# Will this change to a Trainium2 kernel pass its check?

The kernel runs 3 model parts in a row (switch, bloom560, glmedge) on the 8 cores of one Trainium2 chip. It is written with Tile and Bass and kept as a source tree under src/, which a build step joins into one file. The check builds it, runs it in the instruction-level simulator with the race detector on, and compares the outputs with a reference. The source before the change passes.

## The change

~~~diff
--- a/src/glmedge/mlp.py
+++ b/src/glmedge/mlp.py
@@ -52,6 +52,8 @@
     return ticks
 def down(k, hid):
     nc, a, pe = k.nc, k.a, k.pe
+    for n in range(2):
+        residual(k, n)
     for n, cols in enumerate(PIECES):
         out = a.bank(BANKS[n])[:, 0 : cols.stop - cols.start]
         for m in range(FT):
--- a/src/glmedge/sections.py
+++ b/src/glmedge/sections.py
@@ -6,7 +6,7 @@
 def feed(k):
     with section(
         k, "glm_mlp",
-        pe="ps w3g w3u x4n x4 hid3 wd3 ident",
+        pe="ps w3g w3u x4n x4 hid3 wd3 ident pick3 y1b_0 y1b_1",
         act="ps gate3 x4 zeros",
         dve="ps gate3 hid3",
     ):
@@ -23,7 +23,6 @@
     with section(k, "glm_sum", pe="ps same16 parts3_0 parts3_1 parts3_2 parts3_3 parts3_4 pick3 y1b_0 y1b_1", act="ps zeros", dve="ps"):
         touch(k, spare=6)
         for n in range(2):
-            mlp.residual(k, n)
             mlp.add_up(k, n)
         for n in range(2, 5):
             mlp.residual(k, n)
--- a/src/switch/attention.py
+++ b/src/switch/attention.py
@@ -12,7 +12,7 @@
         self.s, self.p, self.pt, self.nat, self.negm, self.rec, self.back = a.s1, a.p1, a.pt1, a.nat1, a.negm1, a.rec1, a.flip
         self.tokens, self.ones, self.ready = tokens, ones, ready
     def v(self, n):
-        self.v1[n] = qkv.values(self.k, n, qkv.project_v(self.k, n, self.tokens, range(4)), self.ones)
+        self.v1[n] = qkv.values(self.k, n, qkv.project_v(self.k, n, self.tokens, range(0 if n else 2, 4)), self.ones)
     def second_q(self):
         k = self.k
         tick = qkv.queries(k, 1, qkv.project(k, qkv.Q, 1, self.tokens), on_act=False)
--- a/src/switch/sections.py
+++ b/src/switch/sections.py
@@ -76,12 +76,13 @@
         for b in range(3):
             x.out(1, b)
         second_k = qkv.project(k, qkv.K, 1, x)
+        k.pool.wait(nc.tensor, got_w[qkv.V])
+        qkv.project_v(k, 0, x, range(2))
         k.pool.wait(nc.vector, first)
         own = qkv.own(k, 0, queries)
         keys.append(qkv.keys(k, 1, second_k, on_act=True))
         for ticket in got_b:
             nc.vector.wait_ge(*ticket)
-        k.pool.wait(nc.tensor, got_w[qkv.V])
         attention.Attention(k, x, ones, {0: [*keys, (k.dve, own)]}, late).run()
 def dispatch(k):
     a = k.a
~~~

## Review

The diff moves residual(k, 0) and residual(k, 1) from section glm_sum into down in src/glmedge/mlp.py, ahead of its loop. Starting from that hunk: which bank does residual write, and what do down and add_up do with the same banks, starts and waits?

~~~text
$ cat -n src/glmedge/mlp.py | sed -n '1,80p'
1	from src.common.arena import BF
2	from src.common.columns import eight
3	from src.common.kernel import ACTF, ALU
4	from src.common.order import finished
5	from src.glmedge.config import FT, KT, PIECES
6	BANKS = (2, 7, 3, 4, 5)
7	class Fold:
8	    def __init__(self, k, w):
9	        self.k, self.w, self.ticks = k, w, {}
10	    def multiply(self, tiles=range(KT), on_dve=False):
11	        k, s, v, w = self.k, self.k.nc.scalar, self.k.nc.vector, self.w
12	        for t in tiles:
13	            x, g = w[:, 0, t, :], eight(k.a, "glmedge_g_m", t)
14	            self.ticks[t] = (k.dve, k.dve(v.tensor_scalar_mul(x, x, g))) if on_dve else (k.act, k.act(s.activation(x, x, ACTF.Copy, scale=g)))
15	    def add(self, tiles=range(KT), done=0):
16	        k, v, w = self.k, self.k.nc.vector, self.w
17	        for t in tiles:
18	            if t >= done:
19	                counter, tick = self.ticks[t]
20	                counter.wait(v, tick)
21	            last = v.scalar_tensor_tensor(w[:, 0, t, :], w[:, 1, t, :], eight(k.a, "glmedge_g_m", t, 1), w[:, 0, t, :], op0=ALU.mult, op1=ALU.add)
22	        k.dve(last)
23	def turn(k):
24	    nc, a, act = k.nc, k.a, k.act
25	    ticks = []
26	    for half, bank in enumerate((5, 6)):
27	        out = a.bank(bank, dtype=BF)[:, 0:512]
28	        for t in range(4):
29	            last = nc.tensor.transpose(out[:, 128 * t : 128 * t + 128], a.x4n[:, 4 * half + t :: KT], a.ident[:])
30	        k.pe.wait(nc.scalar, k.pe(last))
31	        ticks.append(act(nc.scalar.copy(a.x4[:, 4 * half : 4 * half + 4, :], out.rearrange("p (k r) -> p k r", k=4))))
32	    return ticks
33	def gate_up(k, turned):
34	    nc, a, pe, v, s, dve, act = k.nc, k.a, k.pe, k.nc.vector, k.nc.scalar, k.dve, k.act
35	    hid = a.hid3[:].rearrange("p m t -> p (m t)")
36	    ticks = []
37	    for i, w in enumerate((a.w3g, a.w3u)):
38	        for first, n in ((0, 4), (4, 2)):
39	            for m in range(first, first + n):
40	                out = a.bank(3 + 2 * i + first // 4)[:, 128 * (m % 4) : 128 * (m % 4) + 128]
41	                for t in range(KT):
42	                    act.wait(nc.tensor, turned[i or t // 4])
43	                    last = nc.tensor.matmul(out, w[:, 0, t, m::FT], a.x4[:, t, :], start=t == 0, stop=t == KT - 1)
44	            tick = pe(last)
45	            pe.wait(v if i else s, tick)
46	            lo, hi = 128 * first, 128 * (first + n)
47	            if i == 0:
48	                gate = act(s.activation(a.gate3[:, lo:hi], a.bank(3 + first // 4)[:, 0 : hi - lo], ACTF.Silu))
49	            else:
50	                act.wait(v, gate)
51	                ticks.append(dve(v.tensor_tensor(hid[:, lo:hi], a.gate3[:, lo:hi], a.bank(5 + first // 4)[:, 0 : hi - lo], op=ALU.mult)))
52	    return ticks
53	def down(k, hid):
54	    nc, a, pe = k.nc, k.a, k.pe
55	    for n, cols in enumerate(PIECES):
56	        out = a.bank(BANKS[n])[:, 0 : cols.stop - cols.start]
57	        for m in range(FT):
58	            k.dve.wait(nc.tensor, hid[m // 4])
59	            last = nc.tensor.matmul(out, a.hid3[:, m, :], a.wd3[:, m, cols], start=m == 0, stop=m == FT - 1)
60	        eng, c, copy = (nc.scalar, k.act, nc.scalar.copy) if n % 2 else (nc.vector, k.dve, nc.vector.tensor_copy)
61	        pe.wait(eng, pe(last))
62	        c(copy(getattr(a, f"part3_{n}")[:], out), by=2)
63	        finished(k, c, f"part3_{n}", before=1)
64	def rows(n):
65	    return slice(32 * (n // 2), 32 * (n // 2) + 16)
66	def pieces(k):
67	    return [(getattr(k.a, f"y2_{n}")[rows(n), :], cols) for n, cols in enumerate(PIECES)]
68	def total(k, n):
69	    return k.a.bank(n % 2)[rows(n), 0 : PIECES[n].stop - PIECES[n].start]
70	def residual(k, n):
71	    cols, y1b = slice(PIECES[n].start % 1024, (PIECES[n].stop - 1) % 1024 + 1), (k.a.y1b_0, k.a.y1b_1)
72	    k.nc.tensor.matmul(total(k, n), k.a.pick3[0:32, :], y1b[cols.start // 512][0:32, cols.start % 512 : (cols.stop - 1) % 512 + 1], start=True, stop=False)
73	def add_up(k, n):
74	    nc, a = k.nc, k.a
75	    tick = k.pe(nc.tensor.matmul(total(k, n), a.same16[:], getattr(a, f"parts3_{n}")[:], start=False, stop=True))
76	    eng, c, copy = (nc.scalar, k.act, nc.scalar.copy) if n % 2 else (nc.vector, k.dve, nc.vector.tensor_copy)
77	    k.pe.wait(eng, tick)
78	    c(copy(getattr(a, f"y2_{n}")[rows(n), :], total(k, n)), by=2)
79	    finished(k, c, f"y2_{n}", before=1)
~~~

residual(k, 0) and residual(k, 1) start sums in banks 0 and 1 (src/glmedge/mlp.py:68-72), while down uses banks 2, 7, 3, 4, 5. Hazards: y1b or pick3 unwritten or already another tensor's; bank 0 or 1 still read or overwritten before add_up. From the src/glmedge/sections.py hunk: what surrounds feed and glm_sum, and which waits stand there?

~~~text
$ cat -n src/glmedge/sections.py | sed -n '1,60p'
1	from src.bloom560 import mlp as bloom_mlp
2	from src.bloom560.config import FT
3	from src.common.order import finished, section
4	from src.common.warm import touch
5	from src.glmedge import mlp
6	def feed(k):
7	    with section(
8	        k, "glm_mlp",
9	        pe="ps w3g w3u x4n x4 hid3 wd3 ident",
10	        act="ps gate3 x4 zeros",
11	        dve="ps gate3 hid3",
12	    ):
13	        touch(k, act="y2_1 y2_3", dve="y2_0 y2_2 y2_4", spare=None)
14	        finished(k, k.act, "y2_1", "y2_3")
15	        finished(k, k.dve, "y2_0", "y2_2", "y2_4")
16	        k.nc.scalar.preload_act_table_set("silu_and_others")
17	        turned = mlp.turn(k)
18	        bloom_mlp.down(k, 0, 1, range(10, FT))
19	        bloom_mlp.round_own(k, 1, bloom_mlp.add_partial(k, 1))
20	        finished(k, k.pe, "hid2", "pr_1", "wd2_2", "wd2_3")
21	        mlp.down(k, mlp.gate_up(k, turned))
22	def finish(k):
23	    with section(k, "glm_sum", pe="ps same16 parts3_0 parts3_1 parts3_2 parts3_3 parts3_4 pick3 y1b_0 y1b_1", act="ps zeros", dve="ps"):
24	        touch(k, spare=6)
25	        for n in range(2):
26	            mlp.residual(k, n)
27	            mlp.add_up(k, n)
28	        for n in range(2, 5):
29	            mlp.residual(k, n)
30	        for n in range(2, 5):
31	            mlp.add_up(k, n)
~~~

The earlier lines place the residual operands in y1b_0, y1b_1 and pick3 but do not show who writes them. From those names in the diff: where in src/ are they written and placed?

~~~text
$ grep -rnE 'y1b|pick3|glm_mlp|glm_sum|def section|def touch|spare=' src
src/bloom560/sections.py:10:from src.glmedge import mlp as glm_mlp
src/bloom560/sections.py:35:        pool="pick3 sum3",
src/bloom560/sections.py:83:        gate, up = glm_mlp.Fold(k, k.a.w3g), glm_mlp.Fold(k, k.a.w3u)
src/bloom560/sections.py:104:        up = glm_mlp.Fold(k, k.a.w3u)
src/bloom560/sections.py:121:        glm_mlp.Fold(k, k.a.w3u).add(range(2, 8), done=8)
src/bloom560/mlp.py:58:    k.dve(k.nc.vector.tensor_copy((k.a.y1b_0, k.a.y1b_1)[half][:], k.a.ps[:, lo:hi]), by=2)
src/bloom560/mlp.py:59:    finished(k, k.dve, f"y1b_{half}", before=1)
src/bloom560/plan.py:18:    **stack(A0 + 38_944, ("y1b_0", [512], BF), ("y1b_1", [512], BF), ("brow2", [2, 1024], BF), end=A0 + 45_088),
src/switch/sections.py:98:        touch(k, pe="wo1", act="sent", dve="h1", bank=6, spare=5)
src/switch/sections.py:122:        touch(k, pe="compact", act="hc relu1", dve="hid1", spare=5)
src/schedule.py:4:from src.glmedge import mlp as glm_mlp
src/schedule.py:11:    y0, y1 = Rows(k, [a.y0b], k.outs[0]), Rows(k, [a.y1b_0, a.y1b_1], k.outs[1])
src/schedule.py:12:    y2 = Blocks(k, glm_mlp.pieces(k), a.y2all, k.outs[2])
src/schedule.py:44:        parts = [(getattr(a, f"parts3_{n}")[:], getattr(a, f"part3_{n}")[:]) for n in range(len(glm_mlp.PIECES))]
src/common/warm.py:6:def touch(k, pe="", act="", dve="", bank=7, spare=6):
src/common/order.py:19:def section(k, name, **uses):
src/glmedge/sections.py:8:        k, "glm_mlp",
src/glmedge/sections.py:13:        touch(k, act="y2_1 y2_3", dve="y2_0 y2_2 y2_4", spare=None)
src/glmedge/sections.py:23:    with section(k, "glm_sum", pe="ps same16 parts3_0 parts3_1 parts3_2 parts3_3 parts3_4 pick3 y1b_0 y1b_1", act="ps zeros", dve="ps"):
src/glmedge/sections.py:24:        touch(k, spare=6)
src/glmedge/mlp.py:71:    cols, y1b = slice(PIECES[n].start % 1024, (PIECES[n].stop - 1) % 1024 + 1), (k.a.y1b_0, k.a.y1b_1)
src/glmedge/mlp.py:72:    k.nc.tensor.matmul(total(k, n), k.a.pick3[0:32, :], y1b[cols.start // 512][0:32, cols.start % 512 : (cols.stop - 1) % 512 + 1], start=True, stop=False)
src/glmedge/front.py:10:    g.memset(a.pick3[:], 0.0)
src/glmedge/front.py:12:    ramp(a.pick3[:], -2, -1)
src/glmedge/front.py:46:    touch(k, act="gate3 r3", dve="y1r z4", spare=None)
src/glmedge/plan.py:14:    **stack(A0 + 48_160, ("pick3", [16], BF), ("sum3", [64], BF)),
~~~

The grep shows y1b_0 and y1b_1 written by a vector copy out of ps with finished(before=1) at src/bloom560/mlp.py:58-59. glm_mlp itself calls round_own at src/glmedge/sections.py:19 before down. Around that writer: which columns of ps does it read, and does the tensor engine wait for it?

~~~text
$ cat -n src/bloom560/mlp.py | sed -n '1,62p'
1	from src.bloom560.config import FT, KT
2	from src.bloom560.outproj import HALVES
3	from src.common.columns import turned
4	from src.common.kernel import ACTF
5	from src.common.order import finished
6	BANKS = ((None, 2, 7, 3), (4, 5, 6, 3))
7	def up(k, side, ready=None):
8	    nc, a, pe, act, s = k.nc, k.a, k.pe, k.act, k.nc.scalar
9	    x, ticks = (a.h3t, a.h3p)[side], []
10	    for g, number in enumerate(BANKS[side]):
11	        first = number is None
12	        out = [a.bank(3 + m)[:, 0:128] if first else a.bank(number)[:, 128 * m : 128 * m + 128] for m in range(4)]
13	        if (side, g) == (0, 3):
14	            act.wait(nc.tensor, ticks[0])
15	        steps = [(m, t) for m in range(4) for t in range(KT)]
16	        for m, t in sorted(steps, key=lambda step: step[1]) if first else steps:
17	            if first:
18	                ready[t][0].wait(nc.tensor, ready[t][1])
19	            w = getattr(a, f"wu2_{t // 2}")
20	            last = nc.tensor.matmul(out[m], w[:, t % 2, 512 * g + m : 512 * g + 512 : 4], x[:, t, :], start=t == 0, stop=t == KT - 1)
21	        pe.wait(s, pe(last))
22	        for m in range(4):
23	            last = s.activation(a.hid2[:, FT * side + 4 * g + m, :], out[m], ACTF.Gelu_apprx_tanh, bias=turned(a, "bloom560_b_up", 4 * m + g))
24	        ticks.append(act(last))
25	    return ticks
26	def down(k, side, half, tiles, ticks=None, start=False, stop=False):
27	    nc, a, (lo, hi) = k.nc, k.a, HALVES[half]
28	    out = a.bank((2, 7)[half]) if side else a.ps[:, lo:hi]
29	    for m in tiles:
30	        if ticks:
31	            k.act.wait(nc.tensor, ticks[m // 4])
32	        w = getattr(a, f"wd2_{m // 4}")
33	        last = nc.tensor.matmul(out, a.hid2[:, FT * side + m, :], w[:, m % 4, lo:hi], start=start and m == 0, stop=stop and m == FT - 1, skip_group_check=not side)
34	    return k.pe(last)
35	def pick_rows(k, side, ticks=None):
36	    v, a, picked, cols = k.nc.vector, k.a, [], slice(16 * side, 16 * side + 16)
37	    for i, tick in enumerate(ticks or [0]):
38	        n = 4 if ticks else FT
39	        k.act.wait(v, tick)
40	        picked.append(k.dve(v.tensor_copy(a.hr2[:, n * i : n * i + n, cols], a.hid2[:, FT * side + n * i : FT * side + n * i + n, 1:32:2])))
41	    return picked
42	def rows_down(k, picked):
43	    nc, a, done = k.nc, k.a, []
44	    for half, (lo, hi) in enumerate(HALVES):
45	        for m in range(FT):
46	            k.dve.wait(nc.tensor, picked[m // 4])
47	            out, w = a.bank(4 + half)[32 * (m % 4) : 32 * (m % 4) + 32, :], getattr(a, f"wd2_{m // 4}")
48	            last = nc.tensor.matmul(out, a.hr2[:, m, :], w[:, m % 4, lo:hi], start=m < 4, stop=m >= FT - 4)
49	        done.append(k.pe(last))
50	    return done
51	def round_partial(k, half, tick):
52	    k.pe.wait(k.nc.vector, tick)
53	    k.dve(k.nc.vector.tensor_copy((k.a.pp_0, k.a.pp_1)[half][:], k.a.bank((2, 7)[half])), by=2)
54	    finished(k, k.dve, f"pp_{half}", before=1)
55	def round_own(k, half, tick):
56	    lo, hi = HALVES[half]
57	    k.pe.wait(k.nc.vector, tick)
58	    k.dve(k.nc.vector.tensor_copy((k.a.y1b_0, k.a.y1b_1)[half][:], k.a.ps[:, lo:hi]), by=2)
59	    finished(k, k.dve, f"y1b_{half}", before=1)
60	def add_partial(k, half):
61	    lo, hi = HALVES[half]
62	    return k.pe(k.nc.tensor.matmul(k.a.ps[:, lo:hi], k.a.ident[:], (k.a.pr_0, k.a.pr_1)[half][:], start=False, stop=True, skip_group_check=True))
~~~

The lines of src/glmedge/sections.py show touch with spare=6 in glm_sum and spare=None in glm_mlp, and section(...) with use lists, but not what either emits. From the grep hits src/common/order.py:19: what do section and finished wait on, and when?

~~~text
$ cat -n src/common/order.py | sed -n '1,80p'
1	from contextlib import contextmanager
2	class Counter:
3	    def __init__(self, tc, name, engine):
4	        self.sem, self.engine, self.n = tc.alloc_semaphore(name), engine, 0
5	        self.seen = {}
6	    def __call__(self, ins, by=1):
7	        ins.then_inc(self.sem, by)
8	        self.n += by
9	        return self.n
10	    def wait(self, engine, tick):
11	        if tick > self.seen.get(engine, 0):
12	            engine.wait_ge(self.sem, tick)
13	            self.seen[engine] = tick
14	    def reset(self):
15	        self.n, self.seen = 0, {}
16	def finished(k, counter, *names, before=0):
17	    k.early.setdefault((counter.sem, counter.n - before), []).extend(getattr(k.a, x)[:] for x in names)
18	@contextmanager
19	def section(k, name, **uses):
20	    counters = dict(pe=k.pe, act=k.act, dve=k.dve, pool=k.pool)
21	    for c in counters.values():
22	        c.reset()
23	    k.stream.reset()
24	    k.early, done = {}, {}
25	    with k.tc.tile_critical(name=name, done=done):
26	        yield
27	        for which, names in uses.items():
28	            c = counters[which]
29	            assert c.n, (name, which)
30	            done.setdefault((c.sem, c.n), []).extend(getattr(k.a, x)[:] for x in names.split())
31	        for key, tensors in (*k.early.items(), *k.stream.done.items()):
32	            done.setdefault(key, []).extend(tensors)
~~~

section and finished come from src/common/order.py; src/schedule.py:11 and 44 tie y1b and part3 to outputs and exchanges. From those grep hits: in which order do feed, finish and the sections between them run, and what may use ps banks 0 and 1 between glm_mlp and glm_sum?

~~~text
$ cat -n src/schedule.py | sed -n '1,75p'
1	from concourse import mybir
2	from src.bloom560 import sections as bloom
3	from src.common.exchange import Blocks, Rows, exchange, on_rank0, relay
4	from src.glmedge import mlp as glm_mlp
5	from src.glmedge import sections as glm
6	from src.switch import sections as switch
7	from src.switch.fallback import fallback, read_flag
8	HEADS, ROWS = "R p S t -> S p R t", "R (S j) a f -> S (R j) a f"
9	def run(k):
10	    a = k.a
11	    y0, y1 = Rows(k, [a.y0b], k.outs[0]), Rows(k, [a.y1b_0, a.y1b_1], k.outs[1])
12	    y2 = Blocks(k, glm_mlp.pieces(k), a.y2all, k.outs[2])
13	    with k.tc.manual_schedule():
14	        switch.attend(k)
15	        exchange(k, [(a.got1a[0:64], a.mix1a[0:64]), (a.got1b[64:128], a.mix1b[64:128])], rearrange=HEADS)
16	        switch.dispatch(k)
17	        exchange(k, [(a.sent_in[:], a.sent[:])], rearrange=ROWS, sizes=dict(j=16))
18	        switch.expert(k)
19	        exchange(k, [(a.back_in[:], a.back[:])], rearrange=ROWS, sizes=dict(j=16))
20	        fallback(k, read_flag(k))
21	        bloom.begin(k)
22	        quarters = enumerate((a.zall2_0, a.zall2_1, a.zall2_2, a.zall2_3))
23	        exchange(k, [(out[:].rearrange("p r k t -> p r (k t)"), a.z2t[:, b, :, :].rearrange("p k t -> p (k t)")) for b, out in quarters], repeat="R p f -> S p R f")
24	        bloom.attend(k)
25	        y0.own()
26	        exchange(k, [(a.got2[:], a.mix2[:])], rearrange=HEADS)
27	        bloom.project(k)
28	        outs = [a.h3p[:], a.prq3[0:32, :], a.pr_0[:], a.x4n[:], a.pr_1[:]]
29	        with relay(k, outs, y0.moves() + y1.moves(0), sends=1) as to:
30	            to.swap([(a.h3p[:], a.h3t[:])], y0.moves())
31	            bloom.neighbour(k)
32	            to.swap([(a.prq3[0:32, :], a.pq3[32:64, :])])
33	            to.swap([(a.pr_0[:], a.pp_0[:])])
34	            bloom.rows(k)
35	            to.send(a.x4n[:], a.z4[1:32:2, :], repeat="R j f -> S (R j) f")
36	            to.settle()
37	            to.swap([(a.pr_1[:], a.pp_1[:])])
38	            bloom.feed(k)
39	            to.move(y1.moves(0))
40	        on_rank0(k, y0.store)
41	        on_rank0(k, lambda: y1.store(0))
42	        glm.feed(k)
43	        on_rank0(k, y1.own)
44	        parts = [(getattr(a, f"parts3_{n}")[:], getattr(a, f"part3_{n}")[:]) for n in range(len(glm_mlp.PIECES))]
45	        with relay(k, [out for out, _ in parts], y1.moves(1) + y2.moves(), sends=len(parts)) as to:
46	            to.move(y1.moves(1))
47	            on_rank0(k, lambda: y1.store(1))
48	            for part in parts:
49	                to.send(*part, rearrange="R (S j) f -> S (R j) f", sizes=dict(j=16))
50	            glm.finish(k)
51	            y2.own()
52	            to.move(y2.moves())
53	        on_rank0(k, y2.store, mybir.EngineType.Activation)
~~~

run calls on_rank0 and opens a relay block between glm.feed and glm.finish (src/schedule.py:42-50). In glm_mlp, round_own(k, 1) reads ps[:, lo:hi] on the vector engine, and gate_up gives the tensor engine act waits. What are HALVES, PIECES and bank, and does ps reach banks 0 and 1?

~~~text
$ grep -rnE 'HALVES =|PIECES =|def bank|\bps\[|"ps"|\.bank\([01]\)|def project|def values|BANKS? =|class Stream|def (keys|own|queries)\(' src
src/bloom560/sections.py:48:def project(k):
src/bloom560/sections.py:90:        finished(k, k.act, "ps", "hid2", "cols", "part2", "pq3")
src/bloom560/sections.py:109:        finished(k, k.dve, "ps")
src/bloom560/sections.py:120:        finished(k, k.dve, "ps")
src/bloom560/mlp.py:6:BANKS = ((None, 2, 7, 3), (4, 5, 6, 3))
src/bloom560/mlp.py:28:    out = a.bank((2, 7)[half]) if side else a.ps[:, lo:hi]
src/bloom560/mlp.py:58:    k.dve(k.nc.vector.tensor_copy((k.a.y1b_0, k.a.y1b_1)[half][:], k.a.ps[:, lo:hi]), by=2)
src/bloom560/mlp.py:62:    return k.pe(k.nc.tensor.matmul(k.a.ps[:, lo:hi], k.a.ident[:], (k.a.pr_0, k.a.pr_1)[half][:], start=False, stop=True, skip_group_check=True))
src/bloom560/front.py:8:    v.bn_stats(out=a.st2[:, 0, :], in_=a.ps[:, 0:256])
src/bloom560/front.py:9:    two = dve(v.bn_stats(out=a.st2[:, 1, :], in_=a.ps[:, 256:512]))
src/bloom560/front.py:11:    three = act(s.copy(a.y0b[:, 512:768], a.ps[:, 512:768]))
src/bloom560/front.py:13:    rounded = act(s.copy(a.y0b[:, 0:512], a.ps[:, 0:512]))
src/bloom560/outproj.py:6:HALVES = ((0, 512), (512, 1024))
src/bloom560/outproj.py:8:    return k.nc.tensor.matmul(k.a.ps[:, lo : lo + 512], k.a.ones[0:1, :], k.a.brow2[0:1, i, lo : lo + 512], start=start, stop=False, skip_group_check=True)
src/bloom560/outproj.py:14:        nc.tensor.matmul(a.ps[:, lo:hi], a.ident[:], a.y0b[:, at : at + hi - lo], start=False, stop=False, skip_group_check=True)
src/bloom560/outproj.py:15:def project(k):
src/bloom560/outproj.py:20:            last = nc.tensor.matmul(a.ps[:, lo:hi], a.got2[:, r, :], a.wo2[:, r, lo:hi], start=False, stop=r == 7, skip_group_check=True)
src/bloom560/outproj.py:28:        last = v.bn_stats(out=a.st2[:, i, :], in_=a.ps[:, lo:hi])
src/bloom560/outproj.py:35:    first = dve(v.tensor_scalar(a.z3[:, 0:512], a.ps[:, 0:512], a.mv2[:, 0:1], a.mv2[:, 1:2], op0=ALU.subtract, op1=ALU.mult))
src/bloom560/outproj.py:37:    second = act(s.activation(a.z3[:, 512:1024], a.ps[:, 512:1024], ACTF.Identity, bias=a.shift2[:], scale=a.mv2[:, 1:2]))
src/bloom560/qkv.py:9:    def project(self, m, b, free=()):
src/switch/fallback.py:27:        y = a.ps[:, 2048 + lo : 2048 + hi]
src/switch/fallback.py:36:            nc.tensor.matmul(a.ps[:, lo:hi], a.ident[:], a.fterm[:, i, lo:hi], start=False, stop=i == 1, skip_group_check=True)
src/switch/sections.py:38:        sixes = columns.turn_sixes(k, a.bank(1))
src/switch/sections.py:43:        gain = columns.copy_sixes(k, a.bank(1), sixes)
src/switch/route.py:19:    nc.tensor.matmul(ps[:, 0:8], a.below[:], a.mown[:], start=True, stop=True)
src/switch/route.py:20:    nc.tensor.matmul(ps[:, 16:17], a.owner[:].rearrange("p d j -> p (d j)"), a.mine[:, 0:1], start=True, stop=True)
src/switch/route.py:21:    return k.pe(nc.tensor.matmul(ps[0:1, 64:128], a.ones[:, 0:1], a.split[:].rearrange("p r c -> p (r c)"), start=True, stop=True))
src/switch/route.py:25:    dve(v.tensor_copy(a.nrowb[:, 0:1], ps[:, 16:17]))
src/switch/route.py:26:    v.tensor_copy(a.nrow[:, 0:1], ps[:, 16:17])
src/switch/route.py:27:    v.tensor_copy(a.cnt[0:1, :], ps[0:1, 64:128])
src/switch/route.py:28:    ranks = dve(v.scalar_tensor_tensor(a.rank[:], ps[:, 0:8], 1.0, a.mown[:], op0=ALU.add, op1=ALU.mult))
src/switch/route.py:30:    before = pe(nc.tensor.matmul(ps[:, 17:18], a.blocks[:], a.nrowb[:, 0:1], start=True, stop=True))
src/switch/route.py:39:    dve(v.tensor_copy(a.nrow[:, 1:2], ps[:, 17:18]))
src/switch/outproj.py:9:        k.nc.tensor.matmul(k.a.ps[:, lo:hi], k.a.ident[:], k.a.xo[:, lo:hi], start=True, stop=False)
src/switch/outproj.py:10:def project_own(k, i):
src/switch/outproj.py:13:        k.nc.tensor.matmul(k.a.ps[:, lo:hi], k.a.got1a[:, r, :], k.a.wo1[:, r, lo:hi], start=False, stop=r == 7)
src/switch/outproj.py:14:def project_shared(k):
src/switch/outproj.py:20:            last = nc.tensor.matmul(a.ps[rows, lo:hi], a.got1b[64:128, r, :], a.wo1[64:128, r // 2, lo:hi], start=False, stop=r >= 6, skip_group_check=True)
src/switch/outproj.py:28:        squared = act(mean_square(nc, s, a.junk_s[:, lo:hi], a.ps[:, lo:hi], D, a.rr[:, i : i + 1]))
(60 lines in all)
~~~

section resets its counters and lists whole tiles in done under counter values (src/common/order.py:19-32); it emits no wait of its own between the instructions of its body. From the touch calls at src/glmedge/sections.py:13 and 24: what does touch emit, on which banks and with which waits?

~~~text
$ cat -n src/common/warm.py | sed -n '1,40p'
1	from src.common.kernel import ACTF
2	def warm(k, bank, n):
3	    out = k.a.bank(bank) if isinstance(bank, int) else bank
4	    for _ in range(n):
5	        k.nc.tensor.matmul(out, k.a.zeros[:, 0:128], k.a.zeros[:], start=True, stop=True)
6	def touch(k, pe="", act="", dve="", bank=7, spare=6):
7	    nc, column = k.nc, k.a.first_column
8	    for name in pe.split():
9	        nc.tensor.matmul(k.a.bank(bank)[0:1, 0:1], column(name), k.a.zeros[:, 0:1], start=True, stop=True)
10	    for names, eng, c, row in ((act, nc.scalar, k.act, 0), (dve, nc.vector, k.dve, 32)):
11	        cells = [column(name) for name in names.split()] + ([] if spare is None else [k.a.bank(spare)[row : row + 1, 0:1]])
12	        for cell in cells:
13	            rows = slice(0, 128) if cell.shape[0] == 128 else slice(row, row + 1)
14	            last = eng.activation(cell, k.a.zeros[rows, 0:1], ACTF.Copy) if eng is nc.scalar else eng.memset(cell, 0.0)
15	        c.wait(eng, c(last))
16	    return k.dve.n
~~~

For the other half of the diff, the V projection of Attention.v for half 0 is split and its first part moved ahead. From the src/switch/sections.py hunk: what runs before and after, and what does the tensor engine wait for?

~~~text
$ cat -n src/switch/sections.py | sed -n '30,88p'
30	        k.half, k.half_sp = k.pid % 2, k.pid_sp % 2
31	        got_w = qkv.own_first(k, got_w, k.find(nc.gpsimd, got_i) % 2)
32	        x = front.Tokens(k, got_x)
33	        for i in range(4):
34	            x.square(i)
35	            if i % 2:
36	                x.rstd(i // 2)
37	        nc.tensor.wait_ge(*got_s)
38	        sixes = columns.turn_sixes(k, a.bank(1))
39	        for i in range(4):
40	            x.scale(i)
41	            if i % 2:
42	                x.turn(i // 2)
43	        gain = columns.copy_sixes(k, a.bank(1), sixes)
44	        warm(k, 3, 5)
45	        got_b = load.load_bias(k)
46	        load.load_out_projection(k)
47	        load.load_own_tokens(k)
48	        route.load_gates(k)
49	        load.load_expert(k, "gate")
50	        columns.load_rest(k)
51	        load.load_expert(k, "up")
52	        for engine in (nc.scalar, nc.vector):
53	            k.dve.wait(engine, gain)
54	        for b in (1, 0, 2):
55	            x.out(0, b)
56	        k.pool.wait(nc.tensor, got_w[qkv.K])
57	        first_k = qkv.project(k, qkv.K, 0, x)
58	        k.pool.wait(nc.tensor, got_w[qkv.Q])
59	        first_q = qkv.project(k, qkv.Q, 0, x)
60	        for i in range(4, 8):
61	            x.square(i)
62	        x.rstd(2)
63	        x.rstd(3)
64	        for i in range(4, 8):
65	            x.scale(i)
66	            if i % 2:
67	                x.turn(i // 2)
68	        k.dve.wait(nc.gpsimd, k.dve.n)
69	        ones = k.pool(nc.gpsimd.memset(a.v1[:, :, :, 64:65], 1.0))
70	        late = constants.build(k)
71	        k.pool.wait(nc.gpsimd, k.pool(nc.gpsimd.memset(a.got1a[:], 0.0)))
72	        k.pool.wait(nc.gpsimd, k.pool(nc.gpsimd.memset(a.wo1[64:128, 4:8, :], 0.0)))
73	        prepare.zero(k)
74	        keys = [qkv.keys(k, 0, first_k, on_act=True)]
75	        queries = qkv.queries(k, 0, first_q, on_act=True)
76	        for b in range(3):
77	            x.out(1, b)
78	        second_k = qkv.project(k, qkv.K, 1, x)
79	        k.pool.wait(nc.vector, first)
80	        own = qkv.own(k, 0, queries)
81	        keys.append(qkv.keys(k, 1, second_k, on_act=True))
82	        for ticket in got_b:
83	            nc.vector.wait_ge(*ticket)
84	        k.pool.wait(nc.tensor, got_w[qkv.V])
85	        attention.Attention(k, x, ones, {0: [*keys, (k.dve, own)]}, late).run()
86	def dispatch(k):
87	    a = k.a
88	    with section(
~~~

The lines show that the early V part follows the K projection of half 1 (src/switch/sections.py:78), and touch with spare=None and no pe names, as in glm_mlp, writes no bank. The list cut off before the qkv definitions. From the calls in the diff: where in src/switch is project_v defined, and which bank does it use?

~~~text
$ grep -rnE 'def |\.bank\(|_BANK|BANKS|project_v' src/switch
src/switch/experts.py:5:def compaction(k):
src/switch/experts.py:9:        outs = {t: a.bank(bank)[:, 256 * (t % 2) : 256 * (t % 2) + SLOTS] for t in tiles}
src/switch/experts.py:20:def gate_up(k, ready, aside):
src/switch/experts.py:23:    def arriving():
src/switch/experts.py:28:        out, cols = a.bank((6, 5, 4, 7)[m % 4]), slice(m, None, FT)
src/switch/experts.py:44:def down(k, hid, zeros, got):
src/switch/experts.py:49:        first, second = a.bank(low)[:, 0 : hi - lo], a.bank(high)[:, 0 : hi - lo]
src/switch/experts.py:63:def expand(k, hid, done):
src/switch/experts.py:70:            out = a.bank(banks[h])[:, (hi - lo) * h * (lo > 0) : (hi - lo) * (h * (lo > 0) + 1)]
src/switch/experts.py:78:            k.act(nc.scalar.copy(a.back[:, :, lo:hi], a.bank(3).rearrange("p (h f) -> p h f", h=2)))
src/switch/fallback.py:7:def tokens(k):
src/switch/fallback.py:9:    turned = a.bank(2, dtype=BF)[:, 0:768]
src/switch/fallback.py:15:def part(k, e, m):
src/switch/fallback.py:16:    nc, a, ins, out = k.nc, k.a, k.ins, k.a.bank(3)
src/switch/fallback.py:30:def add(k):
src/switch/fallback.py:38:def read_flag(k):
src/switch/fallback.py:40:def fallback(k, flag):
src/switch/sections.py:10:def attend(k):
src/switch/sections.py:38:        sixes = columns.turn_sixes(k, a.bank(1))
src/switch/sections.py:43:        gain = columns.copy_sixes(k, a.bank(1), sixes)
src/switch/sections.py:86:def dispatch(k):
src/switch/sections.py:109:        rows = columns.turn_rest(k, a.bank(7)[:, 420:])
src/switch/sections.py:111:        columns.copy_rest(k, a.bank(7)[:, 420:], rows)
src/switch/sections.py:113:def expert(k):
src/switch/route.py:5:def load_gates(k):
src/switch/route.py:9:def masks(k):
src/switch/route.py:16:def count(k, masked):
src/switch/route.py:17:    nc, a, ps = k.nc, k.a, k.a.bank(7)
src/switch/route.py:22:def sender(k, counted):
src/switch/route.py:23:    nc, a, v, dve, pe, ps = k.nc, k.a, k.nc.vector, k.dve, k.pe, k.a.bank(7)
src/switch/route.py:40:def gated(k):
src/switch/route.py:47:def receiver(k):
src/switch/route.py:56:def overflow(k):
src/switch/route.py:68:def turn(k, ready):
src/switch/route.py:70:    bank = a.bank(7, dtype=BF)
src/switch/front.py:8:def load_x(k, first, n):
src/switch/front.py:13:    def __init__(self, k, got):
src/switch/front.py:15:    def wait(self, engine, *key):
src/switch/front.py:18:    def square(self, i):
src/switch/front.py:26:    def rstd(self, j):
(85 lines in all)
~~~

The diff calls qkv.project_v with a range and then qkv.values. From those names in src/switch: what slots, starts, waits and returned ticks do project, project_v, values, keys and own have, and what guards the V bank?

~~~text
$ cat -n src/switch/qkv.py | sed -n '1,80p'
1	import concourse.bass as bass
2	from src.common.kernel import ACTF
3	from src.switch.config import KT
4	Q, K, V = range(3)
5	def natural(half):
6	    return half.rearrange("p (i t q) -> p t q i", i=4, q=32)
7	def tiles(half, back=False):
8	    x = half.rearrange("p (t u) -> p t u", t=4)
9	    return (x[:, :, ::-1] if back else x).rearrange("p t (q i) -> p t q i", i=4)
10	def load_w(k, *names):
11	    a, ins = k.a, k.ins
12	    return {m: k.stream.load(a.w_raw, a.w_raw[:, m, :, :], ins[f"switch_w_{'qkv'[m]}"][:, :].rearrange("(p k) c -> p k c", p=128)) for m in names}
13	def own_first(k, got, half):
14	    g, w, ticks = k.nc.gpsimd, k.a.w_raw, {}
15	    for m in (K, Q, V):
16	        g.wait_ge(*got[m])
17	        ticks[m] = k.pool(g.tensor_copy(w[:, m, :, 0:64], w[:, m, :, bass.ds(half * 128, 64)]))
18	    return ticks
19	def heads(k, m, t):
20	    return k.a.w_raw[:, m, t, 0:128]
21	def project(k, m, n, tokens):
22	    nc, a = k.nc, k.a
23	    for t in range(KT):
24	        tokens.wait(nc.tensor, "out", n, t)
25	        last = nc.tensor.matmul(a.bank({Q: 6, K: 2}[m] + n), heads(k, m, t), a.h1t[:, t, 512 * n : 512 * n + 512], start=t == 0, stop=t == KT - 1)
26	    return k.pe(last)
27	def keys(k, n, projected, on_act):
28	    nc, out, in_ = k.nc, tiles(k.a.k1[:, 512 * n : 512 * n + 512]), natural(k.a.bank(2 + n))
29	    eng, c, copy = (nc.scalar, k.act, nc.scalar.copy) if on_act else (nc.vector, k.dve, nc.vector.tensor_copy)
30	    k.pe.wait(eng, projected)
31	    return c, c(copy(out, in_))
32	def queries(k, n, projected, on_act):
33	    nc, out, in_ = k.nc, tiles(k.a.qf1[:, 512 * n : 512 * n + 512], back=True), natural(k.a.bank(6 + n))
34	    eng, c = (nc.scalar, k.act) if on_act else (nc.vector, k.dve)
35	    k.pe.wait(eng, projected)
36	    return c, c(eng.activation(out, in_, ACTF.Copy, scale=0.125) if on_act else eng.tensor_scalar_mul(out, in_, 0.125))
37	def own(k, n, ready):
38	    cols = slice(512 * n, 512 * n + 512)
39	    ready[0].wait(k.nc.vector, ready[1])
40	    return k.dve(k.nc.vector.tensor_scalar_mul(k.a.qa1[:, cols], k.a.qf1[:, cols], k.a.side[:, 0:1]))
41	def shared(k):
42	    return k.dve(k.nc.vector.tensor_scalar_mul(k.a.qb1[:], k.a.qf1[:, bass.ds(k.half * 512, 512)], k.a.side[:, 1:2]))
43	VALUES = (4, 5)
44	def project_v(k, n, tokens, parts):
45	    nc, a = k.nc, k.a
46	    for i in parts:
47	        at = 512 * n + 128 * i
48	        for t in range(KT):
49	            tokens.wait(nc.tensor, "out", n, t)
50	            last = nc.tensor.matmul(a.bank(VALUES[n])[:, 128 * i : 128 * i + 128], a.h1t[:, t, at : at + 128], heads(k, V, t), start=t == 0, stop=t == KT - 1)
51	    return k.pe(last)
52	def values(k, n, projected, ones):
53	    a, s = k.a, k.nc.scalar
54	    k.pe.wait(s, projected)
55	    k.pool.wait(s, ones)
56	    return k.act(s.copy(a.v1[:, 4 * n : 4 * n + 4, :, 0:64], a.bank(VALUES[n]).rearrange("p (i h c) -> p i h c", i=4, h=2)))
~~~

The banks of the residuals and the y1b slices are still unproved, since the earlier list broke off. From total and residual (src/glmedge/mlp.py:68-72): what do PIECES and bank evaluate to, and where does the stack hold ps?

~~~text
$ grep -rnE 'PIECES =|PIECES:|^ *(FT|KT).*=|def bank|return .*ps\[|"ps"|ps=|self\.ps|range\(0, 2560|slice\(' src
src/bloom560/config.py:2:KT, KIN, FT = D // 128, DIN // 128, F // 128
src/bloom560/sections.py:90:        finished(k, k.act, "ps", "hid2", "cols", "part2", "pq3")
src/bloom560/sections.py:109:        finished(k, k.dve, "ps")
src/bloom560/sections.py:120:        finished(k, k.dve, "ps")
src/bloom560/mlp.py:36:    v, a, picked, cols = k.nc.vector, k.a, [], slice(16 * side, 16 * side + 16)
src/bloom560/mlp.py:62:    return k.pe(k.nc.tensor.matmul(k.a.ps[:, lo:hi], k.a.ident[:], (k.a.pr_0, k.a.pr_1)[half][:], start=False, stop=True, skip_group_check=True))
src/bloom560/outproj.py:8:    return k.nc.tensor.matmul(k.a.ps[:, lo : lo + 512], k.a.ones[0:1, :], k.a.brow2[0:1, i, lo : lo + 512], start=start, stop=False, skip_group_check=True)
src/bloom560/qkv.py:20:        cols, bank, head_a, head_b = slice(512 * c, 512 * c + 512), a.bank(self.banks[m]), slice(0, 64), slice(64, 128)
src/switch/experts.py:28:        out, cols = a.bank((6, 5, 4, 7)[m % 4]), slice(m, None, FT)
src/switch/config.py:2:KT = D // 128
src/switch/config.py:3:FT = F // 128
src/switch/route.py:21:    return k.pe(nc.tensor.matmul(ps[0:1, 64:128], a.ones[:, 0:1], a.split[:].rearrange("p r c -> p (r c)"), start=True, stop=True))
src/switch/outproj.py:19:            rows = slice(64 * (r % 2), 64 * (r % 2) + 64)
src/switch/qkv.py:38:    cols = slice(512 * n, 512 * n + 512)
src/common/warm.py:13:            rows = slice(0, 128) if cell.shape[0] == 128 else slice(row, row + 1)
src/common/arena.py:25:        self.ps = nc.alloc_psum_tensor("ps", [128, 4096], F32)
src/common/arena.py:31:    def bank(self, b, n=1, dtype=F32):
src/common/arena.py:32:        view = self.ps[:, 512 * b : 512 * (b + n)]
src/common/exchange.py:8:    with k.tc.collective(replica_groups=CORES, shared_outs=[out for out, _ in parts], sems=len(parts) + 1) as cc:
src/common/exchange.py:42:    with k.tc.collective(replica_groups=CORES, shared_outs=outs, sems=len(outs) + sends, stream="swap") as cc:
src/common/exchange.py:102:        for cols in (slice(0, last.start), last):
src/common/softmax.py:4:COLUMNS = (slice(0, 65), slice(65, 130))
src/common/softmax.py:56:            x = slice(128 * lo, 128 * hi)
src/common/softmax.py:58:    def turn(self, u, only=slice(None)):
src/common/softmax.py:90:        return slice(lo, lo + n)
src/common/softmax.py:133:        self.turn(n - 1, slice(0, 1))
src/common/softmax.py:135:        self.turn(n - 1, slice(1, 2))
src/glmedge/config.py:2:KT, FT = R // 128, F // 128
src/glmedge/config.py:4:PIECES = (slice(0, 512), slice(512, 1024), slice(1024, 1536), slice(1536, 1792), slice(1792, 2048))
src/glmedge/sections.py:23:    with section(k, "glm_sum", pe="ps same16 parts3_0 parts3_1 parts3_2 parts3_3 parts3_4 pick3 y1b_0 y1b_1", act="ps zeros", dve="ps"):
src/glmedge/mlp.py:65:    return slice(32 * (n // 2), 32 * (n // 2) + 16)
src/glmedge/mlp.py:71:    cols, y1b = slice(PIECES[n].start % 1024, (PIECES[n].stop - 1) % 1024 + 1), (k.a.y1b_0, k.a.y1b_1)
src/glmedge/load.py:4:        h, rows = i // 4, slice(2 * (i % 4), 2 * (i % 4) + 2)
~~~

The lists gave PIECES[1] as 512 to 1024 and ps as 512 columns per bank, so residual(k, 1) reads y1b_1 and writes bank 1. round_own(k, 1) reads ps[:, 512:1024] and writes y1b_1 on the vector engine. Still open are bank 4 in the switch part and the exchanges between glm_mlp and glm_sum. The question for the check is whether the unordered accesses are reported.

## Verdict

1. The change puts residual(k, 0) and residual(k, 1) before the loop of down (src/glmedge/mlp.py:53-59), and the first half of V for half 0 after the K projection (src/switch/sections.py:78).
2. residual(k, 1) reads y1b_1 and starts a sum in rows 0 to 15 of bank 1 (src/glmedge/mlp.py:64-72; PIECES in src/glmedge/config.py:4; src/common/arena.py:32).
3. In the same section, round_own(k, 1) copies ps[:, 512:1024], which is bank 1, into y1b_1 on the vector engine (src/bloom560/mlp.py:55-59, src/glmedge/sections.py:19).
4. Before, the residual stood in the later section glm_sum, while glm_mlp lists y1b_1 in done under one less than the tick of round_own's copy (by finished with before=1; the copy counts by 2) and ps under its final counts.
5. Now the tensor engine meets in gate_up act waits on turned (line 42), taken from copies before round_own. The dve wait for hid[0] at line 58 follows the residuals. The new names in the pe list of feed act at the end of the section and add no wait inside. Both y1b_1 (read after write) and bank 1 (write after read) are unordered: the hazard fires.
6. residual(k, 0) uses bank 0 and y1b_0, which round_own(k, 1) does not touch.
7. In the switch part, project_v keeps bank 4 and token waits (src/switch/qkv.py:44-51); other users of bank 4 in front and attention were not read and stay open. What uses banks 0 and 1 in the exchanges before glm_sum is also open.
8. Step 5 weighs most: a data race.

Forecast: data race.

## The check

~~~text
tile_stack_switch_bloom560_glmedge.py: 40 modules, 1945 lines
E   concourse.bass_interp.WorkerRaceCondition: Worker process crashed during simulation: 1 (exit code 1), 2 (exit code 1), 3 (exit code 1), 4 (exit code 1), 5 (exit code 1), 6 (exit code 1), 7 (exit code 1), 8 (exit code 1)
E   Worker 1 raised bass_rust.RaceCondition: Single-core race (core 0)
E   READ(timed_kernel/y1b_1_219) without proper synchronization with prior op WRITE(timed_kernel/y1b_1_219) which is DVE instruction #281, but this READ is only synchronized with DVE instructions through #277.
E   Prior Instruction I-4591 : DVE TensorCopy out=[dt.bfloat16@timed_kernel/y1b_1_219_set:[[512, 128], [1, 512]]] in=[dt.float32@ps_set+512:[[4096, 128], [1, 512]]]  update:S[dve]+=2 layer=timed_kernel
E   Current Instruction I-4700 :  PE Matmult out=[dt.float32@ps_set+512:[[4096, 16], [1, 512]]] in=[dt.bfloat16@timed_kernel/y1b_1_219_set:[[512, 32], [1, 512]], dt.bfloat16@timed_kernel/pick3_262_set:[[16, 32], [1, 16]]] start_tensor_calc=True stop_tensor_calc=False tile_size=(32, 32) tile_position=(0, 0)  layer=timed_kernel
E   Prior WRITE AP: PhysicalAccessPattern(ap=[[512, 128], [1, 512]], offset=0, dtype=dt.bfloat16, dynamic_ap_info=None, memref='timed_kernel/y1b_1_219', memsetref='timed_kernel/y1b_1_219_set', shape_register=None, bass_ap=None)
E   Current READ AP: PhysicalAccessPattern(ap=[[512, 32], [1, 512]], offset=0, dtype=dt.bfloat16, dynamic_ap_info=None, memref='timed_kernel/y1b_1_219', memsetref='timed_kernel/y1b_1_219_set', shape_register=None, bass_ap=None)
E   Shadow view of prior WRITE:1884
E   Shadow view of current READ:1977
E   Prior Instruction Traceback:
E     File "test_sim_stack_switch_bloom560_glmedge.py", line 1161, in test_tile_stack_switch_bloom560_glmedge
E       _rtest()
E     File "test_sim_stack_switch_bloom560_glmedge.py", line 867, in test_tile_stack_switch_bloom560_glmedge
E       _ret = tile_stack_switch_bloom560_glmedge_kernel(tc, ins, outs)
E     File "src/main.py:32, in tile_stack_switch_bloom560_glmedge_kernel
E       schedule__run(k)
E     File "src/schedule.py:42, in schedule__run
E       glmedge_sections__feed(k)
E     File "src/glmedge/sections.py:19, in glmedge_sections__feed
E       bloom560_mlp__round_own(k, 1, bloom560_mlp__add_partial(k, 1))
E     File "src/bloom560/mlp.py:58, in bloom560_mlp__round_own
E       k.dve(k.nc.vector.tensor_copy((k.a.y1b_0, k.a.y1b_1)[half][:], k.a.ps[:, lo:hi]), by=2)
E   Current Instruction Traceback:
E     File "test_sim_stack_switch_bloom560_glmedge.py", line 1161, in test_tile_stack_switch_bloom560_glmedge
E       _rtest()
E     File "test_sim_stack_switch_bloom560_glmedge.py", line 867, in test_tile_stack_switch_bloom560_glmedge
E       _ret = tile_stack_switch_bloom560_glmedge_kernel(tc, ins, outs)
E     File "src/main.py:32, in tile_stack_switch_bloom560_glmedge_kernel
E       schedule__run(k)
E     File "src/schedule.py:42, in schedule__run
E       glmedge_sections__feed(k)
E     File "src/glmedge/sections.py:21, in glmedge_sections__feed
E       glmedge_mlp__down(k, glmedge_mlp__gate_up(k, turned))
E     File "src/glmedge/mlp.py:56, in glmedge_mlp__down
E       glmedge_mlp__residual(k, n)
E     File "src/glmedge/mlp.py:74, in glmedge_mlp__residual
E       k.nc.tensor.matmul(glmedge_mlp__total(k, n), k.a.pick3[0:32, :], y1b[cols.start // 512][0:32, cols.start % 512 : (cols.stop - 1) % 512 + 1], start=True, stop=False)
E   caused by RuntimeError: in instruction I-4700: OpDebugInfo(OpDebugInfoData { op_name: None, tensorizer_id: None, filename: Some("tile_stack_switch_bloom560_glmedge.py"), lineno: Some(1059), bass_funcname: Some("glmedge_mlp__residual"), kernel_name: Some("test_tile_stack_switch_bloom560_glmedge:timed_kernel"), 
E   (The other workers' errors are in this exception's `raised`, and on stderr.)
1 failed
~~~

## Finding the cause

The check answered the question: the residual reads y1b_1 ordered only through DVE instruction #277, while the write is #281. A cure must also be safe for bank 0. From src/bloom560/sections.py:109-120: which work writes and reads ps and y1b_0 in bloom.feed, and how is it ordered before glm_mlp?

~~~text
$ cat -n src/bloom560/sections.py | sed -n '76,124p'
76	    nc, v = k.nc, k.nc.vector
77	    with section(
78	        k, "bloom_neighbour",
79	        pe="ps h3p hid2 hr2 wu2_0 wu2_1 wu2_2 wu2_3 wd2_0 wd2_1 wd2_2 wd2_3",
80	        act="colv w3u",
81	        dve="ps colv w3g",
82	    ):
83	        gate, up = glm_mlp.Fold(k, k.a.w3g), glm_mlp.Fold(k, k.a.w3u)
84	        gate.multiply(on_dve=True)
85	        gate.add()
86	        mlp.pick_rows(k, 0)
87	        gelu = mlp.up(k, 1)
88	        nc.scalar.preload_act_table_set(LN_EXP)
89	        sums = glm_front.sum_rows(k, mlp.rows_down(k, mlp.pick_rows(k, 1, gelu)), lambda: mlp.down(k, 1, 0, range(4), gelu, start=True))
90	        finished(k, k.act, "ps", "hid2", "cols", "part2", "pq3")
91	        finished(k, k.dve, "pq3")
92	        up.multiply(range(2))
93	        glm_front.add_kept(k, sums)
94	        finished(k, k.dve, "part2", "x3r", "hid2", "hr2")
95	        mlp.round_partial(k, 0, mlp.down(k, 1, 0, range(4, FT), stop=True))
96	        mlp.down(k, 1, 1, range(3), start=True)
97	def rows(k):
98	    with section(
99	        k, "bloom_rows",
100	        pe="ps hid2 wd2_0 wd2_1 wd2_2 wd2_3",
101	        act="zeros colv w3u r3 gate3 y1r",
102	        dve="colv w3u x3r prq3 y1r r3",
103	    ):
104	        up = glm_mlp.Fold(k, k.a.w3u)
105	        glm_front.normalize(k)
106	        finished(k, k.dve, "z4")
107	        up.multiply(range(2, 8))
108	        mlp.round_partial(k, 1, mlp.down(k, 1, 1, range(3, FT), stop=True))
109	        finished(k, k.dve, "ps")
110	        up.add(range(2), done=2)
111	        mlp.down(k, 0, 0, range(EARLY, FT))
112	def feed(k):
113	    with section(
114	        k, "bloom_mlp",
115	        pe="ps ident hid2 pr_0 wd2_0 wd2_1 wd2_2",
116	        dve="w3u colv",
117	    ):
118	        rest(k, "z4")
119	        mlp.round_own(k, 0, mlp.add_partial(k, 0))
120	        finished(k, k.dve, "ps")
121	        glm_mlp.Fold(k, k.a.w3u).add(range(2, 8), done=8)
122	        mlp.down(k, 0, 1, range(10))
~~~

The verdict left open who else uses bank 4 after the early V matmuls. From VALUES in src/switch/qkv.py:43-50: where in src are attention, front and softmax named?

~~~text
$ grep -rnE '(softmax|attention|front|switch/constants|switch/prepare|arena).*' src
src/main.py:3:from src.common.arena import Arena
src/main.py:30:    arena = Arena(tc, constants.PLAN, switch_plan.PLAN, switch_plan.ROUTE, switch_plan.FALLBACK, bloom_plan.PLAN, glm_plan.PLAN)
src/main.py:31:    k = Kernel(tc, ins, outs, arena)
src/bloom560/sections.py:1:from src.bloom560 import attention, front, load, mlp, outproj, prepare
src/bloom560/sections.py:8:from src.glmedge import front as glm_front
src/bloom560/sections.py:26:        front.norm(k, *ticks)
src/bloom560/sections.py:31:        k, "bloom_attention",
src/bloom560/sections.py:37:        glm_front.constants(k)
src/bloom560/sections.py:46:        attention.attention(k)
src/bloom560/sections.py:67:        kept = glm_front.keep_rows(k, k.pe(biased))
src/bloom560/sections.py:89:        sums = glm_front.sum_rows(k, mlp.rows_down(k, mlp.pick_rows(k, 1, gelu)), lambda: mlp.down(k, 1, 0, range(4), gelu, start=True))
src/bloom560/sections.py:93:        glm_front.add_kept(k, sums)
src/bloom560/sections.py:105:        glm_front.normalize(k)
src/bloom560/front.py:2:from src.common.arena import BF
src/bloom560/plan.py:1:from src.common.arena import A0, BF, F32, W0, WO2, WQ2, WU2, stack
src/bloom560/outproj.py:2:from src.common.arena import BF
src/bloom560/attention.py:2:from src.common.softmax import Units, spread
src/bloom560/attention.py:39:def attention(k):
src/bloom560/prepare.py:3:from src.common.arena import BF
src/bloom560/qkv.py:2:from src.common.arena import BF
src/switch/fallback.py:2:from src.common.arena import BF
src/switch/sections.py:9:from src.switch import attention, experts, front, load, outproj, qkv, route
src/switch/sections.py:13:        k, "switch_attention",
src/switch/sections.py:25:        got_x = front.load_x(k, 0, 2) | front.load_x(k, 2, 2)
src/switch/sections.py:27:        got_x |= front.load_x(k, 4, 4)
src/switch/sections.py:32:        x = front.Tokens(k, got_x)
src/switch/sections.py:86:        attention.Attention(k, x, ones, {0: [*keys, (k.dve, own)]}, late).run()
src/switch/route.py:2:from src.common.arena import BF
src/switch/front.py:1:from src.common.arena import BF
src/switch/plan.py:1:from src.common.arena import A0, BF, F32, I32, W0, WU2, stack
src/switch/outproj.py:1:from src.common.arena import BF
src/switch/attention.py:2:from src.common.softmax import Units, spread
src/common/arena.py:17:        nc.alloc_sbuf_tensor("arena", [128, BYTES], mybir.dt.uint8)
src/common/constants.py:1:from src.common.arena import BF, C0, F32, I32, stack
src/common/columns.py:1:from src.common.arena import BF
src/common/exchange.py:4:from src.common.arena import BF
src/common/softmax.py:1:from src.common.arena import BF
src/common/kernel.py:3:from src.common.arena import I32
src/common/kernel.py:9:    def __init__(self, tc, ins, outs, arena):
src/common/kernel.py:10:        self.tc, self.nc, self.ins, self.outs, self.a = tc, tc.nc, ins, outs, arena
(43 lines in all)
~~~

Attention.v keeps the rest of V for half 0, and the early part fills half of bank 4. From the src/switch/attention.py hunk: when does v(0) run, and what before it could overwrite the early sums?

~~~text
$ cat -n src/switch/attention.py | sed -n '1,70p'
1	from src.common.order import finished
2	from src.common.softmax import Units, spread
3	from src.switch import qkv
4	class Attention(Units):
5	    units = [(0, i, 1024) for i in range(8)] + [(1, i, 1024) for i in range(4)]
6	    on_dve = (1, 3, 5, 7, 9)
7	    def __init__(self, k, tokens, ones, ready, late):
8	        super().__init__(k)
9	        self.late, self.v1 = late, {}
10	        a = k.a
11	        self.key, self.values = a.k1, a.v1
12	        self.s, self.p, self.pt, self.nat, self.negm, self.rec, self.back = a.s1, a.p1, a.pt1, a.nat1, a.negm1, a.rec1, a.flip
13	        self.tokens, self.ones, self.ready = tokens, ones, ready
14	    def v(self, n):
15	        self.v1[n] = qkv.values(self.k, n, qkv.project_v(self.k, n, self.tokens, range(0 if n else 2, 4)), self.ones)
16	    def second_q(self):
17	        k = self.k
18	        tick = qkv.queries(k, 1, qkv.project(k, qkv.Q, 1, self.tokens), on_act=False)
19	        self.ready[4] = [(k.dve, qkv.own(k, 1, tick))]
20	    def shared_q(self):
21	        self.ready[8] = [(self.k.dve, qkv.shared(self.k))]
22	    def score(self, u):
23	        for counter, tick in self.ready.get(u, ()):
24	            counter.wait(self.k.nc.tensor, tick)
25	        super().score(u)
26	    def turn(self, u, *only):
27	        if u < 2:
28	            self.k.act.wait(self.k.nc.tensor, self.v1[u])
29	        super().turn(u, *only)
30	    def mix(self, u):
31	        if u == 0:
32	            self.k.act.wait(self.k.nc.tensor, self.v1[1])
33	        super().mix(u)
34	    def send(self, first, n, on_act=False):
35	        k = self.k
36	        k.pool.wait(k.nc.tensor, self.late)
37	        super().send(first, n, on_act)
38	        if first == 4:
39	            finished(k, k.act, "mix1a")
40	            finished(k, k.dve, "mix1a")
41	    def q(self, head, tile):
42	        return (self.k.a.qb1 if head else self.k.a.qa1)[:, 128 * tile : 128 * tile + 128]
43	    def bias(self, head, tile, n):
44	        table, at = (self.k.a.bias_b, 128 * (3 - tile)) if head else (self.k.a.bias_a, 128 * (7 - tile))
45	        return table[:, at : at + n]
46	    def weights(self, p, j):
47	        return p[:, 512 * (j // 4) + j % 4 : 512 * (j // 4) + 512 : 4]
48	    def sent(self, g, i, n, turned, on_act):
49	        a = self.k.a
50	        return spread(a.mix1a[0:64, :, 64 * g : 64 * g + 64] if g < 2 else a.mix1b[64:128, :, :], i, n, turned)
51	    def run(self):
52	        super().run({
53	            (1, "score"): lambda: self.v(0), (2, "score"): lambda: self.v(1), (3, "score"): self.second_q, (6, "mix"): self.shared_q,
54	        })
~~~

src/switch/sections.py calls front.Tokens methods turn and out before the early V matmuls. From those calls: does any of them use bank 4 or 5, and which counter must the tensor engine wait for before that bank is overwritten?

~~~text
$ cat -n src/switch/front.py | sed -n '8,70p'
8	def load_x(k, first, n):
9	    half, i = first // 4, first % 4
10	    x = k.ins["switch_x"][512 * half : 512 * half + 512, :].rearrange("(p i) f -> p i f", i=4)
11	    return dict.fromkeys(range(first, first + n), k.stream.load(k.a.x1all, k.a.x1all[:, first : first + n, :], x[:, i : i + n, :]))
12	class Tokens:
13	    def __init__(self, k, got):
14	        self.k, self.got, self.ticks, self.squared = k, got, {}, {}
15	    def wait(self, engine, *key):
16	        counter, tick = self.ticks[key]
17	        counter.wait(engine, tick)
18	    def square(self, i):
19	        nc, a = self.k.nc, self.k.a
20	        eng, c, junk = (nc.scalar, self.k.act, a.junk_s) if i in ON_ACT else (nc.vector, self.k.dve, a.junk_v)
21	        eng.wait_ge(*self.got[i])
22	        if eng in self.squared:
23	            c.wait(eng, self.squared[eng])
24	        self.squared[eng] = c(mean_square(nc, eng, junk[:], a.x1all[:, i, :], D, a.r1[:, i : i + 1]))
25	        self.ticks["square", i] = c, self.squared[eng]
26	    def rstd(self, j):
27	        a, s, act = self.k.a, self.k.nc.scalar, self.k.act
28	        r = a.r1[:, 2 * j : 2 * j + 2]
29	        for i in (2 * j, 2 * j + 1):
30	            self.wait(s, "square", i)
31	        act.wait(s, act(s.activation(r, r, ACTF.Ln, bias=EPS)))
32	        self.ticks["rstd", j] = act, act(s.activation(r, r, ACTF.Exp, scale=-0.5))
33	    def scale(self, i):
34	        x, v = self.k.a.x1all[:, i, :], self.k.nc.vector
35	        self.wait(v, "rstd", i // 2)
36	        self.ticks["scale", i] = self.k.dve, self.k.dve(v.tensor_scalar_mul(x, x, self.k.a.r1[:, i : i + 1]))
37	    def turn(self, j):
38	        a, nc, n = self.k.a, self.k.nc, j // 2
39	        for i in (2 * j, 2 * j + 1):
40	            self.wait(nc.tensor, "scale", i)
41	        for c in range(KT):
42	            if j == 2:
43	                self.wait(nc.tensor, "out", 0, c | 1)
44	            for i in (2 * j, 2 * j + 1):
45	                at = 512 * (c % 2) + 128 * (i % 4)
46	                last = nc.tensor.transpose(a.bank(TURNED[c // 2], dtype=BF)[:, at : at + 128], a.x1all[:, i, c::KT], a.ident[:])
47	            if j % 2 and c % 2:
48	                self.ticks["turned", n, c // 2] = self.k.pe, self.k.pe(last)
49	    def out(self, n, b):
50	        a, nc = self.k.a, self.k.nc
51	        eng, counter = (nc.scalar, self.k.act) if b == 1 else (nc.vector, self.k.dve)
52	        self.wait(eng, "turned", n, b)
53	        for c in (2 * b, 2 * b + 1):
54	            out, in_, g = a.h1t[:, c, 512 * n : 512 * n + 512], a.bank(TURNED[b], dtype=BF)[:, 512 * (c % 2) :][:, 0:512], six(a, "switch_g_a", c)
55	            self.ticks["out", n, c] = counter, counter(eng.activation(out, in_, ACTF.Copy, scale=g) if b == 1 else eng.tensor_scalar_mul(out, in_, g))
~~~

Those lines closed the front side of bank 4: the K projection of half 1 waits for out(1, t) of each t, before the early V. In bloom_mlp, a section before glm_mlp, round_own(k, 0) copies bank 0 into y1b_0 on the vector engine, and finished lists y1b_0 under one less than its tick and ps under its tick. v(0) hangs on (1, "score"). From Units: which banks do score(0) and score(1) write?

~~~text
$ cat -n src/common/softmax.py | sed -n '1,75p'
1	from src.common.arena import BF
2	from src.common.kernel import ACTF, ALU
3	from src.common.warm import warm
4	COLUMNS = (slice(0, 65), slice(65, 130))
5	def spread(half, i, n, turned):
6	    if n == 4:
7	        return [(half.rearrange("p s (b j) -> p b s j", b=2), turned.rearrange("p (b s j) -> p b s j", b=2, s=8))]
8	    pairs, at = [], 0
9	    while n:
10	        m, b, s = 2 - i % 2 if n > 1 else 1, i // 2, 4 * (i % 2)
11	        pairs.append((half[:, s : s + 4 * m, 32 * b : 32 * b + 32], turned[:, at : at + 128 * m].rearrange("p (s j) -> p s j", j=32)))
12	        i, n, at = i + m, n - m, at + 128 * m
13	    return pairs
14	class Units:
15	    key = values = s = p = pt = nat = negm = rec = back = None
16	    units = on_dve = ()
17	    fill = ()
18	    def __init__(self, k):
19	        self.k, self.t, self.last = k, {}, len(self.units) - 1
20	    def wait(self, engine, *key):
21	        counter, tick = self.t[key]
22	        counter.wait(engine, tick)
23	    def place(self, u):
24	        return self.units[u][1] % 4
25	    def mixed(self, u):
26	        return (6 + u // 4 % 2 if u < self.last else 7 - u // 4 % 2), self.place(u)
27	    def halves(self, u):
28	        n = self.units[u][2] // 128
29	        mid = (n + 1) // 2 if u == self.last else n
30	        return [(i, lo, hi, bank) for i, lo, hi, bank in ((0, 0, mid, 4 + u % 2), (1, mid, n, 0)) if lo < hi]
31	    def score(self, u):
32	        k, nc, (head, tile, n) = self.k, self.k.nc, self.units[u]
33	        if u >= 2:
34	            self.wait(nc.tensor, "max", u - 2)
35	        out = k.a.bank(2 * (u % 2), 2)
36	        if u in self.fill:
37	            warm(k, 2 * (u % 2), 1)
38	        for x in range(0, n, 512):
39	            last = nc.tensor.matmul(out[:, x : min(n, x + 512)], self.q(head, tile), self.key[:, x : min(n, x + 512)], start=True, stop=True)
40	        self.t["score", u] = k.pe, k.pe(last)
41	    def maximum(self, u):
42	        k, v, (head, tile, n) = self.k, self.k.nc.vector, self.units[u]
43	        self.wait(v, "score", u)
44	        if u >= 2:
45	            self.wait(v, "exp", u - 2, 0)
46	        self.t["max", u] = k.dve, k.dve(v.tensor_tensor_reduce(
47	            out=self.s[:, u % 2, 0:n], in0=k.a.bank(2 * (u % 2), 2)[:, 0:n], in1=self.bias(head, tile, n), scale=-1.0, scalar=3.0e38,
48	            op0=ALU.add, op1=ALU.min, accum_out=self.negm[:, u : u + 1],
49	        ))
50	    def exp(self, u):
51	        k, s = self.k, self.k.nc.scalar
52	        self.wait(s, "max", u)
53	        if u >= 2:
54	            self.wait(s, "turn", u - 2, 0)
55	        for i, lo, hi, _ in self.halves(u):
56	            x = slice(128 * lo, 128 * hi)
57	            self.t["exp", u, i] = k.act, k.act(s.activation(self.p[:, u % 2, x], self.s[:, u % 2, x], ACTF.Exp, bias=self.negm[:, u : u + 1], scale=-1.0))
58	    def turn(self, u, only=slice(None)):
59	        k, nc = self.k, self.k.nc
60	        for i, lo, hi, bank in self.halves(u)[only]:
61	            self.wait(nc.tensor, "exp", u, i)
62	            if u >= 2:
63	                self.wait(nc.tensor, *(("max", u - 1) if i else ("copy", u - 2, 0)))
64	            for j in range(lo, hi):
65	                last = nc.tensor.transpose(k.a.bank(bank, dtype=BF)[:, 128 * (j - lo) : 128 * (j - lo) + 128], self.weights(self.p[:, u % 2, :], j), k.a.ident[:])
66	            self.t["turn", u, i] = k.pe, k.pe(last)
67	    def copy(self, u):
68	        k, nc = self.k, self.k.nc
69	        on_dve = u in self.on_dve or u == self.last
70	        eng, c, copy = (nc.vector, k.dve, nc.vector.tensor_copy) if on_dve else (nc.scalar, k.act, nc.scalar.copy)
71	        for i, lo, hi, bank in self.halves(u):
72	            self.wait(eng, "turn", u, i)
73	            if u >= 2 and not i:
74	                self.wait(eng, "mix", u - 2)
75	            self.t["copy", u, i] = c, c(copy(self.pt[:, u % 2, 128 * lo : 128 * hi], k.a.bank(bank, dtype=BF)[:, 0 : 128 * (hi - lo)]))
~~~

The score order of Units also depends on its run method. From super().run in src/switch/attention.py:52: in which order are score, the hooks, turn and mix emitted, so that the early V in bank 4 is kept until v(0)?

~~~text
$ cat -n src/common/softmax.py | sed -n '76,145p'
76	    def mix(self, u):
77	        k, nc, (bank, place), taken = self.k, self.k.nc, self.mixed(u), COLUMNS[self.units[u][0]]
78	        if u % 4 == 0 and u >= 8:
79	            self.wait(nc.tensor, "sent", u - 8)
80	        if u == self.last:
81	            self.wait(nc.tensor, "sent", u - 7)
82	        out, v, n = k.a.bank(bank)[:, 128 * place : 128 * place + 65], self.values[:].rearrange("p j h e -> p j (h e)"), self.units[u][2] // 128
83	        for i, lo, hi, _ in self.halves(u):
84	            self.wait(nc.tensor, "copy", u, i)
85	            for j in range(lo, hi):
86	                last = nc.tensor.matmul(out, self.pt[:, u % 2, 128 * j : 128 * j + 128], v[:, j, taken], start=j == 0, stop=j == n - 1)
87	        self.t["mix", u] = k.pe, k.pe(last)
88	    def places(self, first, n):
89	        lo = min(self.mixed(u)[1] for u in range(first, first + n))
90	        return slice(lo, lo + n)
91	    def normalize(self, first, n):
92	        k, v, at = self.k, self.k.nc.vector, self.places(first, n)
93	        out = k.a.bank(self.mixed(first)[0]).rearrange("p (u e) -> p u e", u=4)[:, at, :]
94	        self.wait(v, "mix", first + n - 1)
95	        k.dve.wait(v, k.dve(v.reciprocal(self.rec[:, at], out[:, :, 64])))
96	        self.t["nat", first] = k.dve, k.dve(v.tensor_tensor(self.nat[:, at, :], out[:, :, 0:64], self.rec[:, at].unsqueeze(2).broadcast_to([128, n, 64]), op=ALU.mult))
97	    def send(self, first, n, on_act=False):
98	        k, nc, at, head = self.k, self.k.nc, self.places(first, n), self.units[first][0]
99	        self.wait(nc.tensor, "nat", first)
100	        turned = k.a.bank(self.mixed(first)[0], dtype=BF)[0:64, 0:512]
101	        for u in range(at.start, at.stop):
102	            last = nc.tensor.transpose(turned[:, 128 * u : 128 * u + 128], self.nat[:, u, :], self.back[:])
103	        eng, c = (nc.scalar, k.act) if on_act else (nc.vector, k.dve)
104	        k.pe.wait(eng, k.pe(last))
105	        for out, in_ in self.sent(first // 4, at.start, n, turned[:, 128 * at.start : 128 * at.stop], on_act):
106	            last = self.deliver(eng, head, out, in_, on_act)
107	        self.t["sent", first] = c, c(last)
108	    def deliver(self, eng, head, out, in_, on_act):
109	        return eng.copy(out, in_) if on_act else eng.tensor_copy(out, in_)
110	    def run(self, beside):
111	        n = self.last + 1
112	        for step in range(n):
113	            at = lambda place: beside[step, place]() if (step, place) in beside else None
114	            self.score(step)
115	            self.maximum(step)
116	            if step >= 1:
117	                self.exp(step - 1)
118	            at("score")
119	            if step >= 2:
120	                self.turn(step - 2)
121	                self.copy(step - 2)
122	            at("turn")
123	            if step >= 3:
124	                self.mix(step - 3)
125	            at("mix")
126	            if step % 4 == 2 and step >= 6:
127	                self.normalize(step - 6, 4)
128	            if step % 4 == 3 and step >= 7:
129	                self.send(step - 7, 4, on_act=step == n - 1)
130	        self.exp(n - 1)
131	        self.turn(n - 2)
132	        self.copy(n - 2)
133	        self.turn(n - 1, slice(0, 1))
134	        self.mix(n - 3)
135	        self.turn(n - 1, slice(1, 2))
136	        self.copy(n - 1)
137	        warm(self.k, 1, 1)
138	        self.mix(n - 2)
139	        self.normalize(n - 4, 3)
140	        self.mix(n - 1)
141	        self.send(n - 4, 3, on_act=True)
142	        self.normalize(n - 1, 1)
143	        self.send(n - 1, 1)
144	        warm(self.k, 1, 5)
~~~

Held bank sums must survive from glm_mlp to glm_sum. From the relay block at src/schedule.py:45-50: does relay issue anything on the tensor engine or on ps between the two sections?

~~~text
$ cat -n src/common/exchange.py | sed -n '1,80p'
1	from contextlib import contextmanager
2	from concourse import mybir
3	from concourse.replica_groups import get_cc_xor_peer_info
4	from src.common.arena import BF
5	from src.common.kernel import CORES
6	def exchange(k, parts, **pattern):
7	    sent = k.nc.gpsimd.remote_dma_broadcast_local_sem_inc * len(parts)
8	    with k.tc.collective(replica_groups=CORES, shared_outs=[out for out, _ in parts], sems=len(parts) + 1) as cc:
9	        local, sems = cc.sems[0], cc.sems[1:]
10	        for (out, in_), sem in zip(parts, sems):
11	            inc = cc.remote_dma_broadcast_einops(out, in_, remote_sem=sem, local_sem=local, **pattern)
12	            cc.wait_inc(sem, inc, acquire=[out])
13	        cc.wait_inc(local, sent, acquire_for_writing=[in_ for _, in_ in parts], block_collective=True)
14	class Relay:
15	    def __init__(self, k, cc):
16	        self.k, self.cc, self.sems, self.leaving = k, cc, list(cc.sems), []
17	    def take(self, n):
18	        taken, self.sems = self.sems[:n], self.sems[n:]
19	        return taken
20	    def swap(self, pairs, moves=()):
21	        cc, sems = self.cc, self.take(len(pairs) + len(moves))
22	        for arm in self.k.tc.SwitchCoreId([mybir.EngineType.Pool], n=128):
23	            peer, back = (get_cc_xor_peer_info(x, 1, node_id_4=arm.node_id_4) for x in (arm.logical, arm.logical ^ 1))
24	            for (out, in_), sem in zip(pairs, sems):
25	                cc.remote_dma(out, in_, remote_sem=sem, pid=peer.peer_pid, routing_id=peer.peer_routing_id, dma_engine_mask=engines(peer, in_))
26	            for (out, in_), sem in zip(pairs, sems):
27	                cc.wait_inc(sem, engines(back, in_).bit_count(), acquire=[out])
28	            move(cc, arm, moves, sems[len(pairs) :])
29	    def send(self, out, in_, **pattern):
30	        local, sem = self.take(2)
31	        self.cc.wait_inc(sem, self.cc.remote_dma_broadcast_einops(out, in_, remote_sem=sem, local_sem=local, **pattern), acquire=[out])
32	        self.leaving.append((local, in_))
33	    def settle(self):
34	        for local, in_ in self.leaving:
35	            self.cc.wait_inc(local, self.k.nc.gpsimd.remote_dma_broadcast_local_sem_inc, acquire_for_writing=[in_], block_collective=True)
36	        self.leaving = []
37	    def move(self, moves):
38	        send_to_rank0(self.k, self.cc, moves, self.take(len(moves)))
39	@contextmanager
40	def relay(k, outs, moves, sends):
41	    outs = outs + [every for _, every, _ in moves]
42	    with k.tc.collective(replica_groups=CORES, shared_outs=outs, sems=len(outs) + sends, stream="swap") as cc:
43	        to = Relay(k, cc)
44	        yield to
45	        to.settle()
46	def on_rank0(k, work, *engines):
47	    for arm in k.tc.SwitchCoreId([mybir.EngineType.SP, *engines], n=128):
48	        if arm.logical % 8 == 0:
49	            work()
50	def send_to_rank0(k, cc, moves, sems):
51	    for arm in k.tc.SwitchCoreId([mybir.EngineType.Pool], n=128):
52	        move(cc, arm, moves, sems)
53	def move(cc, arm, moves, sems):
54	    rank = arm.logical % 8
55	    if rank:
56	        peer = get_cc_xor_peer_info(arm.logical, rank, node_id_4=arm.node_id_4)
57	        for i, ((part, _, place), sem) in enumerate(zip(moves, sems)):
58	            cc.remote_dma(place(rank), part, remote_sem=sem, pid=peer.peer_pid, routing_id=peer.peer_routing_id, dma_engine_mask=engines(peer, part, i, len(moves)))
59	    else:
60	        peers = [get_cc_xor_peer_info(arm.logical ^ r, r, node_id_4=arm.node_id_4) for r in range(1, 8)]
61	        for i, ((part, every, _), sem) in enumerate(zip(moves, sems)):
62	            cc.wait_inc(sem, sum(engines(peer, part, i, len(moves)).bit_count() for peer in peers), acquire=[every])
63	def engines(peer, part, i=0, of=1):
64	    bits = [1 << b for b in range(16) if peer.peer_dma_mask >> b & 1]
65	    n = max(1, min(part.shape[0] // 4, len(bits)))
66	    if n < len(bits):
67	        n = min(n, len(bits) // min(of, 4))
68	    first = n * i % len(bits)
69	    return sum(bits[first : first + n])
70	class Rows:
71	    def __init__(self, k, tiles, out):
72	        rows, at, self.k, self.parts = out[:, :].rearrange("(b r j) f -> b r j f", b=4, r=8), 0, k, []
73	        for tile in tiles:
74	            n = tile.shape[1]
75	            self.parts.append((tile, k.nc.dram_tensor(f"{tile.name}_all", [4, 8, 32, n], BF), rows[:, :, :, at : at + n]))
76	            at += n
77	    def own(self):
78	        for tile, _, rows in self.parts:
79	            self.k.nc.sync.dma_start(out=rows[:, 0, :, :], in_=tile[:])
80	    def moves(self, i=0):
~~~

relay and exchange showed no tensor-engine work on ps in the lines read. Units scores in banks 0 to 3 before v(0), and turn(0), which writes bank 4, waits for v1[0], so the early V is kept. The remaining cause is the missing wait for round_own(k, 1). Does a wait on its tick alone cure the race?

The message names PE instruction I-4700, residual(k, 1) called from down (src/glmedge/mlp.py:56), which reads y1b_1 and writes bank 1. It is ordered only through DVE instruction #277, while I-4591, the vector copy of round_own(k, 1) (src/bloom560/mlp.py:58) that writes y1b_1 and reads bank 1, is #281. Between add_partial and the residual the tensor engine meets in gate_up only act waits on turned; its first dve wait, for hid[0], stands after the residuals in down. The added loop at the head of down moved the residual into the section of its producer, with no wait of the tensor engine for the vector copy between the two. The same missing wait leaves the overwrite of bank 1 unordered with the vector read.

~~~diff
--- a/src/glmedge/sections.py
+++ b/src/glmedge/sections.py
@@ -17,8 +17,11 @@
         turned = mlp.turn(k)
         bloom_mlp.down(k, 0, 1, range(10, FT))
         bloom_mlp.round_own(k, 1, bloom_mlp.add_partial(k, 1))
+        rounded = k.dve.n
         finished(k, k.pe, "hid2", "pr_1", "wd2_2", "wd2_3")
-        mlp.down(k, mlp.gate_up(k, turned))
+        hid = mlp.gate_up(k, turned)
+        k.dve.wait(k.nc.tensor, rounded)
+        mlp.down(k, hid)
 def finish(k):
     with section(k, "glm_sum", pe="ps same16 parts3_0 parts3_1 parts3_2 parts3_3 parts3_4 pick3 y1b_0 y1b_1", act="ps zeros", dve="ps"):
         touch(k, spare=6)
~~~

The check likely passes. The tensor engine waits for the tick of round_own(k, 1) after gate_up and before the residuals, which orders both y1b_1 and bank 1. The vector copy waits only for add_partial, issued earlier on the tensor engine, so no cycle likely arises.

~~~text
tile_stack_switch_bloom560_glmedge.py: 40 modules, 1948 lines
Relative error of output 0 in the simulator: 4.141e-03
Relative error of output 1 in the simulator: 6.897e-03
Relative error of output 2 in the simulator: 7.866e-03
1 passed
~~~

The fix was run again with one part left out at a time (lines of the changed kernel):
- src/glmedge/sections.py:20: needed; without it: E   NameError: name 'rounded' is not defined
- src/glmedge/sections.py:21: needed; without it: E   concourse.bass_interp.WorkerRaceCondition: Worker process crashed during simulation: 1 (exit code 1), 2 (exit code 1), 3 (exit code 1), 4 (exit code 1), 5 (exit code 1), 6 (exit code 1), 7 (exit c

## Why

The added loop in down (src/glmedge/mlp.py) puts residual(k, 1) into section glm_mlp, where round_own(k, 1) writes y1b_1 by a vector copy out of bank 1. Between add_partial and that residual, gate_up gives the tensor engine waits on act only; the dve wait for hid[0] comes after it. The check raised RaceCondition: the read of y1b_1 was synchronized with DVE instructions only through #277, the write being #281. With k.dve.wait(k.nc.tensor, rounded) ahead of mlp.down the kernel passed. The residual also overwrites bank 1, which the copy reads; the runs do not isolate that conflict.

Here residual(k, 1) passed in a section after the copy's, or in the same section behind a wait for the copy's tick, and failed in the same section without that wait.

Read before the verdict: src/glmedge/mlp.py:1-80, src/glmedge/sections.py:1-60, src/bloom560/mlp.py:1-62, src/common/order.py:1-80, src/schedule.py:1-75, src/common/warm.py:1-40, src/switch/sections.py:30-88, src/switch/qkv.py:1-80.
